# Will this change to a Trainium2 kernel pass its check?

The kernel runs 3 model parts in a row (tinyllama, hgrn, minicpm2) on the 8 cores of one Trainium2 chip. It is written with Tile and Bass and kept as a source tree under src/, which a build step joins into one file. The check builds it, runs it in the instruction-level simulator with the race detector on, and compares the outputs with a reference. The source before the change passes.

## The change

~~~diff
--- a/src/common/consts.py
+++ b/src/common/consts.py
@@ -9,12 +9,13 @@
     ("warm", 1024, FIRST, LAST),
     ("turn", 256, FIRST, "attn"),
     ("mask", 256, FIRST, "attn"),
-    ("landing", 8192, "up2", LAST, 2),
-    ("vec_rows", 256, FIRST, "qkv"),
+    ("landingy0A", 8192, "up2", "qkv3"), ("landingy0B", 8192, "up2", "qkv3"),
+    ("landingy1A", 8192, "tail", LAST), ("landingy1B", 8192, "tail", LAST), ("landingy2", 6144, "tail", LAST),
+    ("vec_rows", 256, FIRST, "proj"),
     ("vec", 34 * 4, FIRST, LAST),
     ("tiny", 64, FIRST, LAST, 48),
     ("sums", 768, "proj", "proj3", 3),
-    ("sums_all", 768, "proj", "tail", 4),
+    ("sums_all", 768, FIRST, "proj3", 4),
     ("pre", 1536, "upA", "proj3", 3),
     ("side", 384, "upA", "proj3", 3),
     ("lift", 384, "upA", "proj3", 2),
@@ -42,8 +43,4 @@
     t = cx.tile("mask", [128, 128], BF16)
     nc.gpsimd.memset(t[:], 0.0)
     nc.gpsimd.affine_select(out=t[:], in_=t[:], compare_op=ALU.is_ge, fill=MASKED, base=0, pattern=[[-1, 128]], channel_multiplier=1)
-def landings(cx):
-    cx.live["landings"] = [cx.tile("landing", [128, 4096], BF16) for _ in range(2)]
-    for t in cx["landings"]:
-        cx.nc.gpsimd.memset(t[:], 0.0)
 
--- a/src/common/exchange.py
+++ b/src/common/exchange.py
@@ -3,69 +3,67 @@
 from src.common.ctx import F32
 GROUPS = [list(range(8))]
 ARMS = 256
-RING = 48
-LOOSE = 2
+SLOTS = 64
 ROWS = "R p f -> S p R f"
-TO_RANK0 = "rank0"
 class Exchange:
-    def __init__(self, cx, order):
-        self.cx, self.order, self.at, self.unread = cx, order, -1, {}
+    def __init__(self, cx, groups):
+        self.cx, self.groups, self.at, self.todo, self.unread = cx, groups, -1, [], {}
         self._open_next()
     def _open_next(self):
         self.at += 1
-        if self.at == len(self.order):
+        if self.at == len(self.groups):
             return
-        cx, (name, stream, tiles) = self.cx, self.order[self.at]
-        self._settle(stream)
-        if stream == TO_RANK0:
-            cx["landings"].reverse()
-            landing = [cx["landings"][0][:]]
-        else:
-            landing = [cx.tile(buffer, shape, dtype, chunk)[:] for buffer, chunk, shape, dtype in tiles]
-        slots = RING if self.at == 0 else 4 if len(tiles) > 1 else 2
-        self.opening = cx.tc.collective(replica_groups=GROUPS, shared_outs=landing, sems=slots, stream=stream, alternate_barrier_sems=stream == TO_RANK0)
+        cx, group = self.cx, self.groups[self.at]
+        self.todo = [name for name, _ in group]
+        self._settle()
+        landing = [cx.tile(buffer, shape, dtype, chunk)[:] for _, tiles in group for buffer, chunk, shape, dtype in tiles]
+        slots = SLOTS if self.at == 0 else 2 * len(landing)
+        self.opening = cx.tc.collective(replica_groups=GROUPS, shared_outs=landing, sems=slots, stream=f"group{self.at % 2}")
         self.cc = self.opening.__enter__()
         self.free = list(self.cc.sems)
-    def _close(self):
-        self.opening.__exit__(None, None, None)
-        self._open_next()
-    def _settle(self, stream):
-        old = list(self.unread)[:-LOOSE] if len(self.unread) > LOOSE else []
-        for key in [*old, *(k for k in self.unread if k[0] == stream)]:
-            if key in self.unread:
-                cc, slot, count, sources = self.unread.pop(key)
-                cc.wait_inc(slot, count, acquire_for_writing=sources, block_collective=True)
+        for name in self.todo:
+            if "landing" + name in cx.live:
+                cx.nc.vector.memset(cx["landing" + name][:], 0.0)
+    def _sent(self, name):
+        assert self.todo.pop(0) == name, name
+        if not self.todo:
+            self.opening.__exit__(None, None, None)
+            self._open_next()
+    def _settle(self, loose=2):
+        for key in list(self.unread)[: max(len(self.unread) - loose, 0)]:
+            cc, slot, count, sources = self.unread.pop(key)
+            cc.wait_inc(slot, count, acquire_for_writing=sources, block_collective=True)
     def finish(self):
-        for key in list(self.unread):
-            self._settle(key[0])
+        self._settle(0)
     def send(self, name, parts, form="repeat", last=True):
-        assert self.order[self.at][0] == name, (self.order[self.at], name)
+        assert self.todo[0] == name, (self.todo, name)
+        self._settle(6)
         cc, arrived, read = self.cc, self.free.pop(), self.free.pop()
         total = 0
         for dst, src, pattern in parts:
             total += cc.remote_dma_broadcast_einops(dst, src, remote_sem=arrived, local_sem=read, **{form: pattern})
         cc.wait_inc(arrived, total, acquire=[dst for dst, _, _ in parts])
         count = len(parts) * self.cx.nc.gpsimd.remote_dma_broadcast_local_sem_inc
-        self.unread[self.order[self.at][1], name, last] = (cc, read, count, [src for _, src, _ in parts])
+        self.unread[name, last] = (cc, read, count, [src for _, src, _ in parts])
         if last:
-            self._close()
+            self._sent(name)
     def send_192(self, name, full, half, sent_full, sent_half):
         self.send(name, [(full, sent_full, ROWS), (half[0:64, 1:9], sent_half, ROWS), (half[64:128, 0:8], sent_half, ROWS)])
     def send_words(self, name, dst, src):
         self.send(name, [(dst[:].bitcast(F32), src[:].bitcast(F32), ROWS)])
     def send_to_rank0(self, name, shape, src):
-        assert self.order[self.at][0] == name, (self.order[self.at], name)
-        cx, cc = self.cx, self.cc
+        assert self.todo[0] == name, (self.todo, name)
+        cx, cc, arrived = self.cx, self.cc, self.free.pop()
         rows, width = shape
-        dst = cx["landings"][0][:rows, : 8 * width].rearrange("p (r f) -> p r f", r=8)
+        dst = cx["landing" + name][:rows, : 8 * width].rearrange("p (r f) -> p r f", r=8)
         for arm in cx.tc.SwitchCoreId([mybir.EngineType.Pool], n=ARMS):
             rank = arm.logical % 8
             peer = _route(arm, rank, 0)
-            cc.remote_dma(dst[:, rank], src, remote_sem=cc.sems[0], pid=peer.peer_pid, routing_id=peer.peer_routing_id, dma_engine_mask=peer.peer_dma_mask)
+            cc.remote_dma(dst[:, rank], src, remote_sem=arrived, pid=peer.peer_pid, routing_id=peer.peer_routing_id, dma_engine_mask=peer.peer_dma_mask)
             if rank == 0:
                 engines = sum(bin(_route(arm, r, 0).peer_dma_mask).count("1") for r in range(8))
-                cc.wait_inc(cc.sems[0], engines, acquire=[dst])
-        self._close()
+                cc.wait_inc(arrived, engines, acquire=[dst])
+        self._sent(name)
         return dst
 def _route(arm, sender, receiver):
     return get_cc_xor_peer_info(arm.logical - arm.logical % 8 + sender, sender ^ receiver, node_id_4=arm.node_id_4)
--- a/src/hgrn/plan.py
+++ b/src/hgrn/plan.py
@@ -8,9 +8,9 @@
     ("keep", 768, "gatesA", "gatesB", 4), ("leave", 768, "gatesA", "gatesB", 2), ("feed", 768, "gatesA", "gatesB", 4),
     ("lift2", 768, "gatesA", "gatesB", 2), ("side2", 384, "gatesA", "gatesB", 4), ("trail", 768, "gatesA", "gatesB", 4),
     ("z", 384, "gatesA", "tail", 4), ("z_full", 3072, "upB", "proj2B"), ("z_half", 3456, "upB", "proj2B"),
-    ("xn2", 1536, "downB", "proj3", 2), ("xg2", 768, "downB", "qkv3", 2), ("xg2_all", 6144, "gatesA", "proj3", 2),
+    ("xn2", 1536, "downB", "proj3", 2), ("xg2", 768, "downB", "qkv3", 2), ("xg2_allA", 6144, "gatesA", "proj3"), ("xg2_allB", 6144, "up2", "proj3"),
     ("row4", 768, "mid", "proj3", 2), ("hid2", 1536, "mid", "proj3", 3),
-    ("part2", 6144, "up2", "up3", 2), ("recv2", 6144, "gatesB", "proj3", 2),
+    ("part2", 6144, "up2", "up3", 2), ("recv2A", 6144, "up2", "proj3"), ("recv2T", 768, "tail", "proj3"), ("recv2D", 5376, "tail", "proj3"),
     ("y1", 1536, "up2", "fin3"), ("x3", 100, "tail", "mix"), ("x3_all", 832, "tail", "qkv3"),
 ]
 def rows_192(name):
@@ -32,13 +32,11 @@
 def _half(c):
     every = [128, 8, 2 * c.n]
     return {
-        "z": ("z" + c.name, c.name, [("z_full", c.name, [128, 8, c.n], BF16), ("z_half", c.name, [128, 9, c.n], BF16)]),
-        "xg2": ("xg2" + c.name, c.name, [("xg2_all", c.name, every, BF16), ("sums_all", "xg2" + c.name, [8, c.n], F32)]),
-        "y1": ("y1" + c.name, "rank0", []),
+        "z": [("z_full", c.name, [128, 8, c.n], BF16), ("z_half", c.name, [128, 9, c.n], BF16)],
+        "xg2": [("xg2_all", c.name, every, BF16), ("sums_all", "xg2" + c.name, [8, c.n], F32)],
+        "y1": [("landing", "y1" + c.name, [128, 4096], BF16)],
     }
-def _part(c, stream):
-    return ("part2" + c.name, stream, [("recv2", c.name, [128, 8, 2 * c.n], BF16)])
-EXCHANGES = {name + c.name: item for c in (A, B) for name, item in _half(c).items()}
-EXCHANGES |= {"part2A": _part(A, "A"), "part2T": _part(TAIL, "T"), "part2D": _part(BODY, "B")}
-EXCHANGES["x3"] = ("x3", "T", [("x3_all", "", [128, 8, 50], BF16)])
+EXCHANGES = {name + c.name: tiles for c in (A, B) for name, tiles in _half(c).items()}
+EXCHANGES |= {"part2" + c.name: [("recv2", c.name, [128, 8, 2 * c.n], BF16)] for c in (A, TAIL, BODY)}
+EXCHANGES["x3"] = [("x3_all", "", [128, 8, 50], BF16)]
 
--- a/src/minicpm2/plan.py
+++ b/src/minicpm2/plan.py
@@ -9,8 +9,8 @@
     ("qz", 1880, "up2", "scores"), ("own3", 48, "up2", "mix"), ("spread3", 48, "mix", "mix"),
     ("p3", 1284, "scores", "mix"), ("pT3", 720, "mix", "mix"), ("p_new", 144, "up2", "mix"),
     ("m4", 768, "mix", "mix"), ("mA", 48, "mix", "fin3"), ("mB", 48, "mix", "fin3"),
-    ("m_full", 384, "tail", "proj3"), ("m_half", 432, "tail", "proj3"),
-    ("xn3", 192, "proj3", "proj3"), ("sq3", 96, "proj3", "proj3"), ("x4", 100, "proj3", "fin3"), ("x4_all", 832, "qkv3", "fin3"),
+    ("m_full", 384, "tail", "proj3"), ("m_half", 448, "tail", "proj3"),
+    ("xn3", 192, "proj3", "proj3"), ("sq3", 96, "proj3", "proj3"), ("x4", 100, "proj3", "fin3"), ("x4_all", 832, "tail", "fin3"),
     ("h4", KT * 24 * 2, "up3", "up3"), ("side3", 960, "up3", "up3"), ("hid3", 960, "up3", "up3"), ("hidT3", 192, "up3", "up3"),
     ("part3", 768, "up3", "fin3"), ("y2", 768, "fin3", "fin3"),
 ]
@@ -30,12 +30,12 @@
     Load("wq3", "up2", "qkv3", by_ktiles(KT, 320, 12, lambda ins: [(at, ins["minicpm2_w_" + x]) for at, x in ((0, "q"), (192, "k"), (256, "v"))])),
     Load("v_past", "gatesB", "mix", _past("minicpm2_v_past")),
     Load("wp3", "upA", "proj3", rows_192("minicpm2_w_o_own")),
-    Load("wgu3", "qkv3", "up3", by_ktiles(KT, 960, 3, lambda ins: [(0, ins["minicpm2_w_gate"]), (480, ins["minicpm2_w_up"])])),
+    Load("wgu3", "scores", "up3", by_ktiles(KT, 960, 3, lambda ins: [(0, ins["minicpm2_w_gate"]), (480, ins["minicpm2_w_up"])])),
     Load("wd3", "mix", "up3", [([120, 4, 1536], _down)]),
 ]
 EXCHANGES = {
-    "m": ("m", "T", [("m_full", "", [128, 8, SEQS], BF16), ("m_half", "", [128, 9, SEQS], BF16)]),
-    "x4": ("x4", "T", [("x4_all", "", [128, 8, 50], BF16)]),
-    "y2": ("y2", "rank0", []),
+    "m": [("m_full", "", [128, 8, SEQS], BF16), ("m_half", "", [128, 9, SEQS], BF16)],
+    "x4": [("x4_all", "", [128, 8, 50], BF16)],
+    "y2": [("landing", "y2", [128, 8 * 384], BF16)],
 }
 
--- a/src/schedule.py
+++ b/src/schedule.py
@@ -11,9 +11,9 @@
 LOADS = p1.LOADS + p2.LOADS + p3.LOADS
 BUFFERS = consts.BUFFERS + p1.BUFFERS + p2.BUFFERS + p3.BUFFERS + [b for load in LOADS for b in load.buffers()]
 EXCHANGES = p1.EXCHANGES | p2.EXCHANGES | p3.EXCHANGES
-ORDER = (
-    "mixA", "mixB", "xg1A", "xg1B", "part1A", "y0gA", "zA", "xg2A", "part1B", "y0gB", "zB", "part2A", "xg2B",
-    "y0A", "part2T", "y0B", "x3", "m", "part2D", "y1A", "x4", "y1B", "y2",
+GROUPS = (
+    ("mixA", "mixB", "xg1A", "xg1B"), ("part1A",), ("y0gA",), ("zA",), ("xg2A", "part1B"), ("y0gB",), ("zB",),
+    ("part2A", "xg2B", "y0A", "y0B"), ("part2T", "x3", "m", "part2D", "y1A", "x4", "y1B", "y2"),
 )
 ORDERED = {getattr(mybir.EngineType, e) for e in ("PE", "Activation", "DVE", "Pool", "SP")}
 ANY = tuple(range(7))
@@ -37,18 +37,18 @@
     inputs.load(cx)
     inputs.load_small(cx)
     vectors.load(cx)
-    cx.stream.feed("wo1", "wgu1")
-    cx.exchange = Exchange(cx, [EXCHANGES[name] for name in ORDER])
+    cx.stream.feed("wo1", "wgu1", "wd1")
+    cx.exchange = Exchange(cx, [[(name, EXCHANGES[name]) for name in group] for group in GROUPS])
 def tinyllama(cx):
     qkv1.run(cx)
     consts.build(cx)
+    attention.run(cx, {1: lambda: attention.send(cx, A), 2: lambda: attention.send(cx, B)})
     vectors.turn(cx)
     gates.prepare(cx)
-    attention.run(cx, {1: lambda: attention.send(cx, A), 2: lambda: attention.send(cx, B)})
     go(project1.run(cx, A, 0), project1.run(cx, B, 1))
     up, scale = mlp1.up_by_rows(cx, A), mlp1.row(cx, A)
     cx.stream.hold(some(up, 1))
-    cx.stream.feed("wd1", "wg2", "wp2", "k_past", "wd2", "wp3")
+    cx.stream.feed("wg2", "wp2", "k_past", "wd2", "wp3")
     some(up, 6)
     some(scale, 1)
     some(up, 3)
@@ -92,7 +92,6 @@
     cx.stream.hold(some(gated, 1))
     cx.stream.feed("v_past")
     go(gated, scan.run(cx, B))
-    consts.landings(cx)
     qkv3.prepare(cx)
     go(up, mlp2.down(cx, A, ANY))
     projected = project2.run(cx, B, 6)
@@ -103,7 +102,7 @@
     go(projected, turning)
     tail, scale = mlp2.up(cx, TAIL, B, ANY, early=True), mlp2.row(cx, B)
     some(tail, 1)
-    go(scale, finish1.store(cx, A, 6), tail, mlp2.down(cx, TAIL, ANY), finish1.store(cx, B, 5))
+    go(scale, finish1.store(cx, A, 6), finish1.store(cx, B, 5), tail, mlp2.down(cx, TAIL, ANY))
 def minicpm2(cx):
     body = (unit for stage in (mlp2.up(cx, BODY, B, (0, 1, 2)), mlp2.down(cx, BODY, (0, 1, 2))) for unit in stage)
     go(finish2.reduce(cx, A, A, 6))
@@ -111,10 +110,10 @@
     go(finish2.reduce(cx, TAIL, B, 6))
     some(body, 1)
     asking = qkv3.run(cx)
-    cx.stream.hold(some(asking, 1))
-    cx.stream.feed("wgu3")
+    some(asking, 1)
     some(body, 1)
     go(asking)
+    cx.stream.feed("wgu3")
     scored = scores.run(cx)
     some(scored, 1)
     some(body, 1)
--- a/src/tinyllama/attention.py
+++ b/src/tinyllama/attention.py
@@ -1,55 +1,54 @@
-from src.common import matmul, softmax, transpose
+from src.common import softmax, transpose
 from src.common.ctx import BF16, F32
 from src.common.exchange import ROWS
 from src.tinyllama import qkv
 from src.tinyllama.config import HEADS, TT
-LAG_NORM, LAG_FLIP, LAG_MIX = 1, 2, 4
+LAG_FLIP, LAG_MIX = 1, 2
 def run(cx, after):
-    items = [(t, head) for t in range(TT) for head in range(HEADS)]
-    cx.live["mix_banks"] = [None] * (HEADS // 2)
+    items = [(t, pair) for t in range(TT) for pair in range(HEADS // 2)]
+    cx.live["mix_banks"] = [cx.bank([128, 384], F32, (4 + pair,)) for pair in range(HEADS // 2)]
     p, pT = {}, {}
+    qkv.tile(cx, 0)
     for n in range(len(items) + LAG_MIX):
         if n < len(items):
-            t, head = items[n]
-            if n == 0:
-                qkv.tile(cx, 0)
-            p[n] = _weights(cx, t, head)
-            matmul.keep_warm(cx, 512 if t < 2 else 256, 7)
-            if head == 1 and t + 1 < TT:
+            t, pair = items[n]
+            p[n] = _weights(cx, t, pair)
+            if pair == 0 and t + 1 < TT:
                 qkv.tile(cx, t + 1)
-        if 0 <= n - LAG_NORM < len(items):
-            weights, total = p[n - LAG_NORM]
-            softmax.normalise(cx, weights, total)
         if 0 <= n - LAG_FLIP < len(items):
-            pT[n - LAG_FLIP] = _flip(cx, p.pop(n - LAG_FLIP)[0], *items[n - LAG_FLIP])
+            pT[n - LAG_FLIP] = [_flip(cx, weights, total, items[n - LAG_FLIP][0]) for weights, total in p.pop(n - LAG_FLIP)]
         if 0 <= n - LAG_MIX:
-            t, head = items[n - LAG_MIX]
-            _mix(cx, pT.pop(n - LAG_MIX), t, head)
-            if head == HEADS - 1 and t in after:
+            t, pair = items[n - LAG_MIX]
+            _mix(cx, pT.pop(n - LAG_MIX), t, pair)
+            if pair == HEADS // 2 - 1 and t in after:
                 after[t]()
-def _weights(cx, t, head):
-    nc, at, keys = cx.nc, (head % 2) * 64, (t + 1) * 128
-    ps = cx.bank([128, keys], F32, (0, 1, 6))
-    q, k = cx["qT"][at : at + 64, head // 2, t * 128 : keys], cx["kT"][at : at + 64, :keys]
-    nc.tensor.matmul(ps[:], lhsT=q, rhs=k, start=True, stop=False)
-    nc.tensor.matmul(ps[:, t * 128 :], lhsT=cx["ident"][:], rhs=cx["mask"][:], start=False, stop=True)
-    p = cx.tile("p", [128, keys], BF16)
-    return p[:], softmax.exponents(cx, ps[:], p[:])
-def _flip(cx, p, t, head):
+def _weights(cx, t, pair):
+    nc, keys, out = cx.nc, (t + 1) * 128, []
+    banks = [cx.bank([128, keys], F32, (0, 1, 6)) for _ in range(2)]
+    for side, ps in enumerate(banks):
+        at = side * 64
+        q, k = cx["qT"][at : at + 64, pair, t * 128 : keys], cx["kT"][at : at + 64, :keys]
+        nc.tensor.matmul(ps[:], lhsT=q, rhs=k, start=True, stop=False)
+    for ps in banks:
+        nc.tensor.matmul(ps[:, t * 128 :], lhsT=cx["ident"][:], rhs=cx["mask"][:], start=False, stop=True)
+    for ps in banks:
+        p = cx.tile("p", [128, keys], BF16)
+        out.append((p[:], softmax.exponents(cx, ps[:], p[:])))
+    return out
+def _flip(cx, p, total, t):
     nc = cx.nc
+    softmax.normalise(cx, p, total)
     ps = cx.bank([128, t + 1, 128], BF16, (2, 3))
     for j in range(t + 1):
         transpose.to_bank(cx, ps[:, j, :], [(0, p[:, j * 128 : j * 128 + 128])])
     pT = cx.tile("pT", [128, t + 1, 128], BF16)
     nc.scalar.copy(pT[:], ps[:])
     return pT
-def _mix(cx, pT, t, head):
-    if t == 0 and head % 2 == 0:
-        cx["mix_banks"][head // 2] = cx.bank([128, 384], F32, (4 + head // 2,))
-    at = (head % 2) * 64
-    out = cx["mix_banks"][head // 2][at : at + 64, t * 128 : t * 128 + 128]
-    for j in range(t + 1):
-        cx.nc.tensor.matmul(out, lhsT=cx["v"][:, j, :], rhs=pT[:, j, :], start=j == 0, stop=j == t)
+def _mix(cx, both, t, pair):
+    for side, pT in enumerate(both):
+        out = cx["mix_banks"][pair][side * 64 : side * 64 + 64, t * 128 : t * 128 + 128]
+        for j in range(t + 1):
+            cx.nc.tensor.matmul(out, lhsT=cx["v"][:, j, :], rhs=pT[:, j, :], start=j == 0, stop=j == t)
 def send(cx, chunk):
     nc = cx.nc
     mixT = cx.tile("mixT", [128, 2, chunk.n], BF16)
--- a/src/tinyllama/plan.py
+++ b/src/tinyllama/plan.py
@@ -10,9 +10,9 @@
     ("qT", 1536, "qkv", "attn"), ("kT", 768, "qkv", "attn"), ("v", 384, "qkv", "attn"),
     ("p", 768, "attn", "attn", 5), ("pT", 768, "attn", "attn", 6),
     ("mixT", 768, "attn", "upA", 2), ("mix_all", 6144, "in", "proj", 2),
-    ("xn1", 1536, "proj", "mid", 2), ("xg1", 768, "proj", "upB", 2), ("xg1_allA", 6144, "attn", "upA"), ("xg1_allB", 6144, "attn", "upB"),
+    ("xn1", 1536, "proj", "mid", 2), ("xg1", 768, "proj", "upB", 2), ("xg1_allA", 6144, "in", "upA"), ("xg1_allB", 6144, "in", "upB"),
     ("row2", 768, "upA", "upB", 2), ("hid1A", 2304, "upA", "upB"), ("hid1B", 2304, "upA", "downB"),
-    ("part1", 6144, "upA", "gatesB"), ("recv1", 6144, "proj", "mid"),
+    ("part1", 6144, "upA", "gatesB"), ("recv1A", 6144, "proj", "upB"), ("recv1B", 6144, "gatesA", "mid"),
     ("y0", 768, "upB", "tail", 2), ("y0g", 768, "upB", "up2", 2), ("y0g_all", 6144, "upA", "gatesB"),
 ]
 def _p_major(name, chunk):
@@ -33,7 +33,7 @@
     Load("wq", "in", "qkv", [([128, 4, 256], _p_major("tinyllama_w_q", 4)(k)) for k in range(0, KT, 4)]),
     Load("wo1", "in", "proj", by_ktiles(KT, 256, 8, lambda ins: [(0, ins["tinyllama_w_o"])])),
     Load("wgu1", "in", "upB", by_ktiles(KT, 2 * HIDDEN + 64, 2, lambda ins: [(0, ins["tinyllama_w_gate"]), (HIDDEN + 64, ins["tinyllama_w_up"])])),
-    Load("wd1", "upA", "downB", _down + [([128, 1, 2048], _down_last, _pad)]),
+    Load("wd1", "in", "downB", _down + [([128, 1, 2048], _down_last, _pad)]),
 ]
 def join_ends(cx, piece):
     t = cx.stream.arrived["wgu1"][piece]
@@ -41,11 +41,11 @@
 def _half(c):
     every = [128, 8, 2 * c.n]
     return {
-        "mix": ("mix" + c.name, c.name, [("mix_all", c.name, every, BF16)]),
-        "xg1": ("xg1" + c.name, c.name, [("xg1_all", c.name, every, BF16), ("sums_all", "xg1" + c.name, [8, c.n], F32)]),
-        "part1": ("part1" + c.name, c.name, [("recv1", c.name, every, BF16)]),
-        "y0g": ("y0g" + c.name, c.name, [("y0g_all", c.name, every, BF16), ("sums_all", "y0g" + c.name, [8, c.n], F32)]),
-        "y0": ("y0" + c.name, "rank0", []),
+        "mix": [("mix_all", c.name, every, BF16)],
+        "xg1": [("xg1_all", c.name, every, BF16), ("sums_all", "xg1" + c.name, [8, c.n], F32)],
+        "part1": [("recv1", c.name, every, BF16)],
+        "y0g": [("y0g_all", c.name, every, BF16), ("sums_all", "y0g" + c.name, [8, c.n], F32)],
+        "y0": [("landing", "y0" + c.name, [128, 4096], BF16)],
     }
-EXCHANGES = {name + c.name: item for c in (A, B) for name, item in _half(c).items()}
+EXCHANGES = {name + c.name: tiles for c in (A, B) for name, tiles in _half(c).items()}
 
--- a/src/tinyllama/qkv.py
+++ b/src/tinyllama/qkv.py
@@ -1,4 +1,4 @@
-from src.common import matmul, norm, transpose
+from src.common import norm, transpose
 from src.common.ctx import ALU, BF16, F32
 from src.tinyllama import inputs
 from src.tinyllama.config import D, KT, TT
@@ -13,12 +13,12 @@
     for k in range(KT):
         if k == 4:
             inputs.spread(cx)
+        if k == 11:
+            _tables(cx)
         for ps, w in zip(banks, weights):
             nc.tensor.matmul(ps[:], lhsT=w(k), rhs=cx["h1"][:, k, :], start=k == 0, stop=k == KT - 1)
-    matmul.keep_warm(cx, 4096, 0)
     kv, q0, q1 = banks
     raw_kv, raw_q = cx.tile("raw_kv", [128, 384], BF16), cx.tile("raw_q", [128, 2, 384], BF16)
-    _tables(cx)
     nc.scalar.mul(raw_kv[0:64], kv[0:64], 0.125)
     nc.vector.tensor_copy(raw_q[:, 0, :], q0[:])
     nc.scalar.copy(raw_q[:, 1, :], q1[:])
~~~

## Review

The diff moves sums_all to start at FIRST, lengthens vec_rows to proj, and places vectors.turn after attention.run. The first hunk is in src/common/consts.py. Which buffers does the file declare, with which sizes and lifetimes, and which tiles do build and the mask code write?

~~~text
$ cat -n src/common/consts.py | sed -n '1,50p'
1	from src.common.ctx import ALU, BF16, F32
2	from src.common.timeline import FIRST, LAST
3	MASKED = -(2.0**100)
4	BUFFERS = [
5	    ("ident", 256, FIRST, LAST),
6	    ("ident32", 512, FIRST, LAST),
7	    ("ones32", 512, FIRST, LAST),
8	    ("ones", 2, FIRST, LAST),
9	    ("warm", 1024, FIRST, LAST),
10	    ("turn", 256, FIRST, "attn"),
11	    ("mask", 256, FIRST, "attn"),
12	    ("landing", 8192, "up2", LAST, 2),
13	    ("vec_rows", 256, FIRST, "qkv"),
14	    ("vec", 34 * 4, FIRST, LAST),
15	    ("tiny", 64, FIRST, LAST, 48),
16	    ("sums", 768, "proj", "proj3", 3),
17	    ("sums_all", 768, "proj", "tail", 4),
18	    ("pre", 1536, "upA", "proj3", 3),
19	    ("side", 384, "upA", "proj3", 3),
20	    ("lift", 384, "upA", "proj3", 2),
21	    ("sq", 768, "proj", "tail", 2),
22	    ("y_own", 1024, "up2", LAST, 2),
23	]
24	def _diagonal(nc, t, value, base, columns):
25	    nc.gpsimd.affine_select(out=t, in_=t, compare_op=ALU.not_equal, fill=value, base=base, pattern=[[-1, columns]], channel_multiplier=1)
26	def identity(cx, name, dtype):
27	    t = cx.tile(name, [128, 128], dtype)
28	    cx.nc.gpsimd.memset(t[:], 0.0)
29	    _diagonal(cx.nc, t[:], 1.0, 0, 128)
30	def warm(cx):
31	    cx.nc.vector.memset(cx.tile("warm", [128, 512], BF16)[:], 0.0)
32	def build(cx):
33	    nc = cx.nc
34	    nc.vector.memset(cx.tile("ones32", [128, 128], F32)[:], 1.0)
35	    nc.vector.memset(cx.tile("ones", [128, 1], BF16)[:], 1.0)
36	    t = cx.tile("turn", [128, 128], BF16)
37	    nc.gpsimd.memset(t[:], 0.0)
38	    for block in range(4):
39	        up = block % 2 == 0
40	        _diagonal(nc, t[:, block * 32 : block * 32 + 32], -1.0 if up else 1.0, -32 * block + (-32 if up else 32), 32)
41	    nc.vector.memset(cx.tile("ones_row", [1, 192], BF16)[:], 1.0)
42	    t = cx.tile("mask", [128, 128], BF16)
43	    nc.gpsimd.memset(t[:], 0.0)
44	    nc.gpsimd.affine_select(out=t[:], in_=t[:], compare_op=ALU.is_ge, fill=MASKED, base=0, pattern=[[-1, 128]], channel_multiplier=1)
45	def landings(cx):
46	    cx.live["landings"] = [cx.tile("landing", [128, 4096], BF16) for _ in range(2)]
47	    for t in cx["landings"]:
48	        cx.nc.gpsimd.memset(t[:], 0.0)
~~~

The declarations show vec_rows with 256 bytes ending at qkv before the change, turn and mask ending at attn, and sums_all with 4 buffers. The schedule hunk moves vectors.turn(cx) behind attention.run. Which tiles does src/common/vectors.py read and write in load and turn, and which values does only turn produce?

~~~text
$ cat -n src/common/vectors.py | sed -n '1,60p'
1	from concourse import bass
2	from src.common.ctx import BF16, F32
3	ROWS = {
4	    "tinyllama_g_m": 0, "hgrn_g_a": 2, "hgrn_g_m": 4, "hgrn_b_u": 6, "hgrn_b_f": 8, "minicpm2_g_a": 10, "minicpm2_g_m": 22,
5	}
6	COUNT = 34
7	OWNED = ("hgrn_g_a", "hgrn_g_m")
8	def load(cx):
9	    nc = cx.nc
10	    t = cx.tile("vec_rows", [COUNT, 128], BF16)
11	    nc.vector.memset(t[:], 0.0)
12	    for name, row in ROWS.items():
13	        v = cx.ins[name]
14	        v = v[bass.ds((cx.pid % 6) * 256, 256)] if name in OWNED else v[:]
15	        queue = nc.sync if name in OWNED else nc.scalar
16	        full = v.shape[0] // 128
17	        queue.dma_start(out=t[row : row + full, :], in_=v[: full * 128].rearrange("(r c) -> r c", c=128))
18	        if v.shape[0] % 128:
19	            queue.dma_start(out=t[row + full : row + full + 1, : v.shape[0] % 128], in_=v[full * 128 :].rearrange("(r c) -> r c", r=1))
20	    b = cx.tile("bias_o", [1, 256], BF16)
21	    nc.sync.dma_start(out=b[:], in_=cx.ins["hgrn_b_o"][bass.ds((cx.pid % 6) * 256, 256)].unsqueeze(0))
22	def turn(cx):
23	    nc, t = cx.nc, cx["vec_rows"]
24	    ps = cx.bank([128, COUNT], BF16, (7,))
25	    nc.tensor.transpose(ps[:], t[:], cx["ident"][:COUNT, :COUNT])
26	    nc.vector.tensor_copy(cx.tile("vec", [128, COUNT], F32)[:], ps[:])
27	def columns(cx, name, count):
28	    return cx["vec"][:, ROWS[name] : ROWS[name] + count]
29	def column(cx, name, n=0):
30	    at = ROWS[name] + n
31	    return cx["vec"][:, at : at + 1]
~~~

vectors.turn transposes vec_rows through bank 7 and makes vec, which columns and column read. The diff also moves _tables(cx) in src/tinyllama/qkv.py inside the k loop. Which banks, tiles and engines do _tables and the q and k code there use?

~~~text
$ cat -n src/tinyllama/qkv.py | sed -n '1,80p'
1	from src.common import matmul, norm, transpose
2	from src.common.ctx import ALU, BF16, F32
3	from src.tinyllama import inputs
4	from src.tinyllama.config import D, KT, TT
5	BANKS = (4, 5, 6)
6	def run(cx):
7	    nc = cx.nc
8	    inputs.join_kv(cx)
9	    for t in range(TT):
10	        inputs.turn(cx, t)
11	    banks = [cx.bank([128, 384], F32, (b,)) for b in BANKS]
12	    weights = [lambda k: cx["wkv"][:, k, :], *(lambda k, m=m: cx.stream.ktile("wq", k)[:, m * 128 : m * 128 + 128] for m in range(2))]
13	    for k in range(KT):
14	        if k == 4:
15	            inputs.spread(cx)
16	        for ps, w in zip(banks, weights):
17	            nc.tensor.matmul(ps[:], lhsT=w(k), rhs=cx["h1"][:, k, :], start=k == 0, stop=k == KT - 1)
18	    matmul.keep_warm(cx, 4096, 0)
19	    kv, q0, q1 = banks
20	    raw_kv, raw_q = cx.tile("raw_kv", [128, 384], BF16), cx.tile("raw_q", [128, 2, 384], BF16)
21	    _tables(cx)
22	    nc.scalar.mul(raw_kv[0:64], kv[0:64], 0.125)
23	    nc.vector.tensor_copy(raw_q[:, 0, :], q0[:])
24	    nc.scalar.copy(raw_q[:, 1, :], q1[:])
25	    nc.vector.tensor_copy(raw_kv[64:128], kv[64:128])
26	    cx.tile("qT", [128, 2, 384], BF16), cx.tile("kT", [128, 384], BF16), cx.tile("v", [128, TT, 64], BF16)
27	def _tables(cx):
28	    scale = cx.live["scale1"] = norm.scale_columns(cx, cx["sums1"][:], D)
29	    row = norm.row_broadcast(cx, scale, "row1", (7,))
30	    cx.live["tables"] = [cx.tile("turned", [128, 384], F32) for _ in range(2)]
31	    for ps, out in zip(cx["angle_banks"], cx["tables"]):
32	        cx.nc.vector.tensor_tensor(out=out[:], in0=ps[:], in1=row[:], op=ALU.mult)
33	def tile(cx, t):
34	    nc, tokens = cx.nc, slice(t * 128, t * 128 + 128)
35	    kv, q, qT, kT = cx["raw_kv"], cx["raw_q"], cx["qT"], cx["kT"]
36	    _rotate(cx, kv[0:64, tokens].unsqueeze(1), tokens, kT[0:64, tokens].unsqueeze(1))
37	    nc.scalar.copy(kT[64:128, tokens], kT[0:64, tokens])
38	    _rotate(cx, q[:, :, tokens], tokens, qT[:, :, tokens])
39	    ps = cx.bank([128, 64], BF16, (7,))
40	    transpose.to_bank(cx, ps, [(0, kv[64:128, tokens])])
41	    nc.vector.tensor_scalar(out=cx["v"][:, t, :], in0=ps[:], scalar1=cx["scale1"][:, t : t + 1], scalar2=None, op0=ALU.mult)
42	def _rotate(cx, raw, tokens, out):
43	    nc, (n, m, width) = cx.nc, raw.shape
44	    cos, sin = (x[:n, tokens].unsqueeze(1).to_broadcast([n, m, width]) for x in cx["tables"])
45	    swapped = cx.bank([128, m, width], F32, (7,))
46	    nc.tensor.matmul(swapped[:n], lhsT=cx["turn"][:n, :n], rhs=raw, start=True, stop=True)
47	    straight, crossed = cx.tile("rot", [128, m, width], F32), cx.tile("rot", [128, m, width], F32)
48	    nc.gpsimd.tensor_tensor(out=straight[:n], in0=raw, in1=cos, op=ALU.mult)
49	    nc.vector.tensor_tensor(out=crossed[:n], in0=swapped[:n], in1=sin, op=ALU.mult)
50	    nc.vector.tensor_tensor(out=out, in0=straight[:n], in1=crossed[:n], op=ALU.add)
~~~

The diff splits recv1 and changes lifetimes in src/tinyllama/plan.py. Which tiles hold the tables, what sizes and lifetimes do they and their neighbours carry, and which loads are live with them?

~~~text
$ cat -n src/tinyllama/plan.py | sed -n '1,52p'
1	from src.common.chunks import A, B
2	from src.common.ctx import BF16, F32
3	from src.common.stream import Load, by_ktiles
4	from src.tinyllama.config import HIDDEN, KT
5	BUFFERS = [
6	    ("x", 4096, "in", "qkv", 3), ("x_own", 1536, "in", "proj"), ("junk", 4096, "in", "qkv"), ("h1", 12288, "in", "qkv"),
7	    ("sums1", 12, "in", "qkv"), ("gain1", 32, "in", "qkv"), ("wkv", 4096, "in", "qkv"),
8	    ("angles", 768, "in", "qkv", 2), ("turned", 1536, "qkv", "attn", 2), ("row1", 1536, "qkv", "qkv"),
9	    ("raw_kv", 768, "qkv", "attn"), ("raw_q", 1536, "qkv", "attn"), ("rot", 1024, "attn", "attn", 6),
10	    ("qT", 1536, "qkv", "attn"), ("kT", 768, "qkv", "attn"), ("v", 384, "qkv", "attn"),
11	    ("p", 768, "attn", "attn", 5), ("pT", 768, "attn", "attn", 6),
12	    ("mixT", 768, "attn", "upA", 2), ("mix_all", 6144, "in", "proj", 2),
13	    ("xn1", 1536, "proj", "mid", 2), ("xg1", 768, "proj", "upB", 2), ("xg1_allA", 6144, "attn", "upA"), ("xg1_allB", 6144, "attn", "upB"),
14	    ("row2", 768, "upA", "upB", 2), ("hid1A", 2304, "upA", "upB"), ("hid1B", 2304, "upA", "downB"),
15	    ("part1", 6144, "upA", "gatesB"), ("recv1", 6144, "proj", "mid"),
16	    ("y0", 768, "upB", "tail", 2), ("y0g", 768, "upB", "up2", 2), ("y0g_all", 6144, "upA", "gatesB"),
17	]
18	def _p_major(name, chunk):
19	    def piece(k):
20	        def fill(ins, t):
21	            return [(t[:], ins[name].rearrange("(p kt) n -> p kt n", kt=KT)[:, k : k + chunk])]
22	        return fill
23	    return piece
24	def _kv_piece(ins, t):
25	    return [(t[:, i], ins["tinyllama_w_" + x].rearrange("(p kt) n -> p kt n", kt=KT)) for i, x in enumerate("kv")]
26	def _down_last(ins, t):
27	    return [(t[0:64, 0], ins["tinyllama_w_down"][640:704])]
28	def _pad(nc, t):
29	    nc.vector.memset(t[64:128, 0], 0.0)
30	_down = by_ktiles(5, 2048, 2, lambda ins: [(0, ins["tinyllama_w_down"][0:640])])
31	LOADS = [
32	    Load("wkv_raw", "in", "qkv", [([128, 2, KT, 64], _kv_piece)]),
33	    Load("wq", "in", "qkv", [([128, 4, 256], _p_major("tinyllama_w_q", 4)(k)) for k in range(0, KT, 4)]),
34	    Load("wo1", "in", "proj", by_ktiles(KT, 256, 8, lambda ins: [(0, ins["tinyllama_w_o"])])),
35	    Load("wgu1", "in", "upB", by_ktiles(KT, 2 * HIDDEN + 64, 2, lambda ins: [(0, ins["tinyllama_w_gate"]), (HIDDEN + 64, ins["tinyllama_w_up"])])),
36	    Load("wd1", "upA", "downB", _down + [([128, 1, 2048], _down_last, _pad)]),
37	]
38	def join_ends(cx, piece):
39	    t = cx.stream.arrived["wgu1"][piece]
40	    cx.nc.scalar.copy(t[:, :, HIDDEN : HIDDEN + 64], t[:, :, 2 * HIDDEN :])
41	def _half(c):
42	    every = [128, 8, 2 * c.n]
43	    return {
44	        "mix": ("mix" + c.name, c.name, [("mix_all", c.name, every, BF16)]),
45	        "xg1": ("xg1" + c.name, c.name, [("xg1_all", c.name, every, BF16), ("sums_all", "xg1" + c.name, [8, c.n], F32)]),
46	        "part1": ("part1" + c.name, c.name, [("recv1", c.name, every, BF16)]),
47	        "y0g": ("y0g" + c.name, c.name, [("y0g_all", c.name, every, BF16), ("sums_all", "y0g" + c.name, [8, c.n], F32)]),
48	        "y0": ("y0" + c.name, "rank0", []),
49	    }
50	EXCHANGES = {name + c.name: item for c in (A, B) for name, item in _half(c).items()}
~~~

qkv.py lines 27-32 show _tables using bank 7, the angle_banks and sums1; line 46 reads the turn tile, and plan.py shows recv1 and xg1_allA lifetimes. Hazards open: the new landing memset after __enter__, banks 7 and angles, overlapping lifetimes, engine order. What does src/schedule.py emit, and where is the Exchange opened?

~~~text
$ cat -n src/schedule.py | sed -n '1,80p'
1	from concourse import bass, mybir
2	from src.common import arena, consts, matmul, vectors
3	from src.common.chunks import A, B, BODY, TAIL
4	from src.common.ctx import BF16, F32, Ctx
5	from src.common.exchange import Exchange
6	from src.common.stream import Stream
7	from src.common.weave import run as go, some
8	from src.tinyllama import plan as p1, inputs, qkv as qkv1, attention, project as project1, mlp as mlp1, finish as finish1
9	from src.hgrn import plan as p2, gates, scan, project as project2, mlp as mlp2, finish as finish2
10	from src.minicpm2 import plan as p3, cache, qkv as qkv3, scores, mix, project as project3, mlp as mlp3, finish as finish3
11	LOADS = p1.LOADS + p2.LOADS + p3.LOADS
12	BUFFERS = consts.BUFFERS + p1.BUFFERS + p2.BUFFERS + p3.BUFFERS + [b for load in LOADS for b in load.buffers()]
13	EXCHANGES = p1.EXCHANGES | p2.EXCHANGES | p3.EXCHANGES
14	ORDER = (
15	    "mixA", "mixB", "xg1A", "xg1B", "part1A", "y0gA", "zA", "xg2A", "part1B", "y0gB", "zB", "part2A", "xg2B",
16	    "y0A", "part2T", "y0B", "x3", "m", "part2D", "y1A", "x4", "y1B", "y2",
17	)
18	ORDERED = {getattr(mybir.EngineType, e) for e in ("PE", "Activation", "DVE", "Pool", "SP")}
19	ANY = tuple(range(7))
20	def run(tc, ins, outs):
21	    places = arena.solve(BUFFERS)
22	    with tc.tile_pool(name="arena", bufs=1) as sbuf, tc.psum_pool(name="banks", bufs=1) as psum:
23	        cx = Ctx(tc, dict(ins), outs, sbuf, psum, places)
24	        owned = bass.ds((cx.pid % 6) * 256, 256)
25	        for name in ("hgrn_w_o", "minicpm2_w_o"):
26	            cx.ins[name + "_own"] = cx.ins[name][:, owned]
27	        cx.stream = Stream(cx, LOADS)
28	        with tc.manual_schedule(engines=ORDERED):
29	            start(cx)
30	            hgrn(cx, tinyllama(cx))
31	            minicpm2(cx)
32	            cx.exchange.finish()
33	def start(cx):
34	    consts.warm(cx)
35	    consts.identity(cx, "ident", BF16)
36	    consts.identity(cx, "ident32", F32)
37	    inputs.load(cx)
38	    inputs.load_small(cx)
39	    vectors.load(cx)
40	    cx.stream.feed("wo1", "wgu1")
41	    cx.exchange = Exchange(cx, [EXCHANGES[name] for name in ORDER])
42	def tinyllama(cx):
43	    qkv1.run(cx)
44	    consts.build(cx)
45	    vectors.turn(cx)
46	    gates.prepare(cx)
47	    attention.run(cx, {1: lambda: attention.send(cx, A), 2: lambda: attention.send(cx, B)})
48	    go(project1.run(cx, A, 0), project1.run(cx, B, 1))
49	    up, scale = mlp1.up_by_rows(cx, A), mlp1.row(cx, A)
50	    cx.stream.hold(some(up, 1))
51	    cx.stream.feed("wd1", "wg2", "wp2", "k_past", "wd2", "wp3")
52	    some(up, 6)
53	    some(scale, 1)
54	    some(up, 3)
55	    go(scale)
56	    some(up, 4)
57	    scale, down = mlp1.row(cx, B), mlp1.down(cx, A, ANY)
58	    some(scale, 1)
59	    go(up)
60	    up = mlp1.up(cx, B, early=True)
61	    some(up, 1)
62	    go(scale)
63	    some(up, 1)
64	    go(down)
65	    return up
66	def hgrn(cx, up):
67	    summed = finish1.reduce(cx, A, 6)
68	    some(up, 2)
69	    some(summed, 1)
70	    some(up, 1)
71	    go(summed)
72	    go(up)
73	    cx.stream.feed("wgu2", count=3)
74	    p2.join_ends(cx)
75	    go(gates.run(cx, A, (0, 1, 2, 3, 4)), scan.run(cx, A))
76	    down, projected = mlp1.down(cx, B, ANY), project2.run(cx, A, 6)
77	    some(down, 6)
78	    cx.stream.hold(some(projected, 1))
79	    cx.stream.feed("wgu2")
80	    some(down, 1)
~~~

Exchange._open_next in the diff calls cx.tc.collective with shared_outs and memsets the group's landing tiles after __enter__. Which files and lines of the library define collective, shared_outs and its opening barrier?

~~~text
$ grep -rnE 'def collective|shared_outs|alternate_barrier_sems|block_collective' lib/concourse
(library or docs, not printed)
~~~

qkv.py line 31 names angle_banks, and the diff makes _tables run at k equal to 11 while banks 4, 5 and 6 accumulate. Which lines read or write angle_banks, sums1, angles or the tile vec_rows?

~~~text
$ grep -rnE 'angle_banks|sums1|gain1|"angles"|def tile|def bank|def spread|sums_all|columns?\(cx|"row1"|keep_warm|vec_rows' src
src/main.py:7:def tile_stack_tinyllama_hgrn_minicpm2_kernel(tc, ins, outs):
src/minicpm2/qkv.py:23:    return h, norm.scale_columns(cx, sums[:], D)
src/schedule.py:126:    matmul.keep_warm(cx, 8192, 3)
src/schedule.py:128:    matmul.keep_warm(cx, 6144, 3)
src/common/norm.py:4:def scale_columns(cx, sums, dim):
src/common/norm.py:37:    scale = scale_columns(cx, ps[:], dim)
src/common/ctx.py:11:    def tile(self, name, shape, dtype, chunk=""):
src/common/ctx.py:25:    def bank(self, shape, dtype, ring):
src/common/consts.py:13:    ("vec_rows", 256, FIRST, "qkv"),
src/common/consts.py:17:    ("sums_all", 768, "proj", "tail", 4),
src/common/vectors.py:10:    t = cx.tile("vec_rows", [COUNT, 128], BF16)
src/common/vectors.py:23:    nc, t = cx.nc, cx["vec_rows"]
src/common/vectors.py:27:def columns(cx, name, count):
src/common/vectors.py:29:def column(cx, name, n=0):
src/common/matmul.py:9:def keep_warm(cx, columns, bank):
src/common/residual.py:13:    g = vectors.columns(cx, gain, 2).unsqueeze(2).to_broadcast([128, 2, n])
src/common/residual.py:24:    cx.exchange.send(name + chunk.name, [(cx["sums_all" + name + chunk.name][:], sums[:], "R p f -> S (R p) f")])
src/tinyllama/inputs.py:7:    nc.sync.dma_start(out=cx.tile("gain1", [128, KT], BF16)[:], in_=cx.ins["tinyllama_g_a"].rearrange("(p kt) -> p kt", kt=KT))
src/tinyllama/inputs.py:17:        a = cx.tile("angles", [128, TT, 4, 32], BF16)
src/tinyllama/inputs.py:23:def spread(cx):
src/tinyllama/inputs.py:24:    cx.live["angle_banks"] = []
src/tinyllama/inputs.py:31:        cx["angle_banks"].append(ps)
src/tinyllama/inputs.py:44:        gain = cx["gain1"][:, g : g + 4].unsqueeze(2).to_broadcast([128, 4, 128])
src/tinyllama/inputs.py:46:    sums = cx["sums1"] if t else cx.tile("sums1", [128, TT], F32)
src/tinyllama/mlp.py:9:    return norm.gathered_row(cx, cx["sums_allxg1" + chunk.name][:], chunk.groups, D, "row2", (7,), chunk.name)
src/tinyllama/plan.py:7:    ("sums1", 12, "in", "qkv"), ("gain1", 32, "in", "qkv"), ("wkv", 4096, "in", "qkv"),
src/tinyllama/plan.py:8:    ("angles", 768, "in", "qkv", 2), ("turned", 1536, "qkv", "attn", 2), ("row1", 1536, "qkv", "qkv"),
src/tinyllama/plan.py:45:        "xg1": ("xg1" + c.name, c.name, [("xg1_all", c.name, every, BF16), ("sums_all", "xg1" + c.name, [8, c.n], F32)]),
src/tinyllama/plan.py:47:        "y0g": ("y0g" + c.name, c.name, [("y0g_all", c.name, every, BF16), ("sums_all", "y0g" + c.name, [8, c.n], F32)]),
src/tinyllama/attention.py:17:            matmul.keep_warm(cx, 512 if t < 2 else 256, 7)
src/tinyllama/qkv.py:18:    matmul.keep_warm(cx, 4096, 0)
src/tinyllama/qkv.py:28:    scale = cx.live["scale1"] = norm.scale_columns(cx, cx["sums1"][:], D)
src/tinyllama/qkv.py:29:    row = norm.row_broadcast(cx, scale, "row1", (7,))
src/tinyllama/qkv.py:31:    for ps, out in zip(cx["angle_banks"], cx["tables"]):
src/tinyllama/qkv.py:33:def tile(cx, t):
src/hgrn/gates.py:7:    cx.nc.vector.tensor_scalar(out=half[:], in0=vectors.columns(cx, "hgrn_b_f", 2), scalar1=1.5, scalar2=0.5, op0=ALU.add, op1=ALU.mult)
src/hgrn/gates.py:12:    scale = norm.gathered_row(cx, cx["sums_ally0g" + chunk.name][:OWNERS], chunk.groups, D, "row3", (7,), chunk.name)
src/hgrn/gates.py:40:    nc.vector.scalar_tensor_tensor(out=feed[:], in0=lift[:], scalar=vectors.column(cx, "hgrn_b_u", n)[:rows], in1=leave[:], op0=ALU.add, op1=ALU.mult)
src/hgrn/mlp.py:6:    return norm.gathered_row(cx, cx["sums_allxg2" + whole.name][:OWNERS], whole.groups, D, "row4", (7,), whole.name)
src/hgrn/plan.py:36:        "xg2": ("xg2" + c.name, c.name, [("xg2_all", c.name, every, BF16), ("sums_all", "xg2" + c.name, [8, c.n], F32)]),
~~~

The schedule showed the Exchange opened in start. The diff starts recv2A, xg2_allB and both landingy0 tiles at up2, though the group opens once zB is sent. What do ctx.py and arena.py in src/common do with the place of a tile?

~~~text
$ grep -rnE 'FIRST|LAST|PHASES|release|places|offset|alloc|\bsbuf\b|phase|def |"mid"|return |exchange\.' src/common
src/common/transpose.py:2:def to_bank(cx, ps, blocks, at=0):
src/common/transpose.py:3:    for offset, src in blocks:
src/common/transpose.py:6:        cx.nc.tensor.transpose(ps[at : at + m, offset : offset + k], src, cx["ident"][p : p + k, p : p + k])
src/common/norm.py:4:def scale_columns(cx, sums, dim):
src/common/norm.py:8:    return rsqrt(cx, mean)
src/common/norm.py:9:def rsqrt(cx, x):
src/common/norm.py:21:    return better
src/common/norm.py:22:def row_broadcast(cx, scale, name, ring, chunk=""):
src/common/norm.py:30:    return out
src/common/norm.py:31:def gathered_row(cx, sums, groups, dim, name, ring, chunk):
src/common/norm.py:41:def square_sums(cx, squares, groups, out, ring):
src/common/norm.py:49:def total(cx, parts):
src/common/norm.py:52:    return out
src/common/ctx.py:6:    def __init__(self, tc, ins, outs, sbuf, psum, places):
src/common/ctx.py:8:        self.sbuf, self.psum, self.places = sbuf, psum, places
src/common/ctx.py:11:    def tile(self, name, shape, dtype, chunk=""):
src/common/ctx.py:12:        place = name + chunk if name + chunk in self.places else name
src/common/ctx.py:13:        offset, step, slots = self.places[place]
src/common/ctx.py:20:        t = self.sbuf.tile(list(shape), dtype, offset=offset + (turn % slots) * step, name=f"{name}{turn}")
src/common/ctx.py:22:        return t
src/common/ctx.py:23:    def __getitem__(self, name):
src/common/ctx.py:24:        return self.live[name]
src/common/ctx.py:25:    def bank(self, shape, dtype, ring):
src/common/ctx.py:28:        return self.psum.tile(list(shape), dtype, offset=ring[turn % len(ring)] * BANK, name=f"bank{ring[turn % len(ring)]}")
src/common/arena.py:6:def solve(buffers):
src/common/arena.py:16:        places, top = _place(sorted(rows, key=lambda r: (-weight[r[1]], r[1])))
src/common/arena.py:18:            return places
src/common/arena.py:21:def _place(rows):
src/common/arena.py:22:    placed, places = [], {}
src/common/arena.py:30:        places[name] = (at, step, slots)
src/common/arena.py:31:    return places, max(o + t for o, t, _, _ in placed)
src/common/arena.py:32:def _needed(rows):
src/common/arena.py:33:    return {stage: sum(r[0] for r in rows if r[2] <= n <= r[3]) for stage, n in STAGE.items()}
src/common/stream.py:5:    def __init__(self, name, first, last, pieces):
src/common/stream.py:7:    def buffers(self):
src/common/stream.py:14:        return out
src/common/stream.py:16:    def __init__(self, cx, loads):
src/common/stream.py:20:        self.ring = [cx.tc.alloc_semaphore(f"weights{i}") for i in range(RING)]
src/common/stream.py:21:    def feed(self, *names, count=None):
src/common/stream.py:26:    def hold(self, instruction):
(108 lines in all)
~~~

What happens to slots when two collectives share a stream while a local wait of the earlier one is not yet executed, and who may write shared_outs after opening?

~~~text
$ cat -n lib/concourse/tile.py | sed -n '600,668p'
(library or docs, not printed)
~~~

The grep of src/common printed ctx.py line 20, which places each tile by offset in the arena. In the diff the landing memset follows __enter__. When is the ready signal issued, and does it cover later writes to shared_outs?

~~~text
$ cat -n lib/concourse/tile.py | sed -n '668,732p'
(library or docs, not printed)
~~~

ctx.py line 13 takes offset, step and slots from arena.solve, and line 20 makes the tile there. Lifetimes in the diff move in stage names. In what order do the stages stand, and what limit does the arena apply?

~~~text
$ grep -rnE . src/common/arena.py
1:import random
2:from src.common.timeline import STAGE
3:LIMIT = 207 * 1024
4:ALIGN = 32
5:TRIES = 2000
6:def solve(buffers):
7:    rows = []
8:    for name, size, first, last, *slots in buffers:
9:        step, slots = -(-size // ALIGN) * ALIGN, slots[0] if slots else 1
10:        rows.append((step * slots, name, STAGE[first], STAGE[last], step, slots))
11:    assert len({r[1] for r in rows}) == len(rows), "two buffers share a name"
12:    tops = []
13:    for seed in range(TRIES):
14:        shuffle = random.Random(seed)
15:        weight = {r[1]: r[0] * (r[3] - r[2] + 2) * shuffle.uniform(0.4, 1.0) for r in rows}
16:        places, top = _place(sorted(rows, key=lambda r: (-weight[r[1]], r[1])))
17:        if top <= LIMIT:
18:            return places
19:        tops.append(top)
20:    raise AssertionError(f"no room: {min(tops)}; needed by stage {_needed(rows)}")
21:def _place(rows):
22:    placed, places = [], {}
23:    for total, name, first, last, step, slots in rows:
24:        at = 0
25:        for low, high in sorted((o, o + t) for o, t, f, l in placed if f <= last and first <= l):
26:            if at + total <= low:
27:                break
28:            at = max(at, high)
29:        placed.append((at, total, first, last))
30:        places[name] = (at, step, slots)
31:    return places, max(o + t for o, t, _, _ in placed)
32:def _needed(rows):
33:    return {stage: sum(r[0] for r in rows if r[2] <= n <= r[3]) for stage, n in STAGE.items()}
~~~

The arena places by inclusive stage lifetimes under 207 KiB; the stage order was not in that file. Exchange in the diff memsets the landing after __enter__. Does anything in src/tinyllama/finish.py order a peer's y0A send behind data from rank 0 that follows its memset?

~~~text
$ cat -n src/tinyllama/finish.py | sed -n '1,60p'
1	from src.common import residual
2	from src.common.ctx import ACT, BF16
3	def reduce(cx, chunk, bank):
4	    nc, n = cx.nc, chunk.n
5	    y = cx.tile("y0", [128, 2, n], BF16, chunk.name)
6	    residual.reduce_received(cx, cx["recv1" + chunk.name], cx["xn1" + chunk.name][:], y[:], (bank,))
7	    residual.gather_with_gain(cx, chunk, y[:], "hgrn_g_a", "y0g")
8	    sq = cx.tile("sq", [128, 2, n], BF16, "y0g" + chunk.name)
9	    nc.scalar.activation(out=sq[:], in_=y[:], func=ACT.Square)
10	    yield
11	    residual.send_sums(cx, chunk, "y0g")
12	    yield
13	def store(cx, chunk, bank):
14	    residual.store(cx, "y0", cx["y0" + chunk.name], chunk, cx.outs[0], 8, (bank,))
15	    yield
~~~

The lines of src/tinyllama/finish.py do not settle the question: store at lines 13-14 calls residual.store with the bank it is given, and the residual body was not read. Closed are the ring of sums_all, the vec_rows lifetime and the moved _tables. Open remain the landing memset order, late local waits, the stage order and the arena limit. Does the changed kernel pass the check?

## Verdict

1. The change groups exchanges on two streams, loosens local waits, starts buffers at other stages, moves _tables into the k loop, and moves vectors.turn behind attention. 2. Vectors: vec_rows now lives to proj; its reader is vectors.py:25. The printed readers of vec are residual.py:13 and gates.py:7 and 40. consts.build still precedes attention, so turn and mask exist. 3. _tables (qkv.py:27-32) uses bank 7, while the accumulation uses 4, 5 and 6; turned and row1 start at qkv, where arena.py:25 keeps them off x, h1 and sums1, which end there inclusively. The banks of inputs.spread were not read. 4. sums_all has 4 slots; six tiles take slots 0, 1, 2, 3, 0, 1, so y0gB and xg2B reuse the slots of xg1A and xg1B, likely read much earlier. 5. Weights: p holds at most 4 of 5 tiles, and pT 4 of 6. 6. Largest risk: landing memsets follow __enter__, and a peer could write rank 0 first. Formerly they preceded the opening. Sends of y0A likely follow the row made from rank 0's xg2B sums, which follow its memset; residual.store was not read, so this stays open. 7. Sources with late local waits are likely ordered by later data from peers; open. 8. Arena fit and the stage order were not computed; open. The weight of these falls on a pass.

Forecast: passes.

## The check

~~~text
tile_stack_tinyllama_hgrn_minicpm2.py: 41 modules, 1369 lines
Relative error of output 0 in the simulator: 4.647e-03
Relative error of output 1 in the simulator: 6.338e-03
Relative error of output 2 in the simulator: 6.594e-03
1 passed
~~~

## What the pass rests on

The kernel passed, so the earlier open hazards did not fire. The changed attention keeps the p tiles of two pairs alive at once, as the diff's LAG_FLIP of 1 shows. How does ctx.tile move through the slots of a place, and does it keep or release the former tile there?

~~~text
$ cat -n src/common/ctx.py | sed -n '1,30p'
1	from concourse import mybir
2	BF16, F32, I32 = mybir.dt.bfloat16, mybir.dt.float32, mybir.dt.int32
3	ALU, ACT = mybir.AluOpType, mybir.ActivationFunctionType
4	BANK = 2048
5	class Ctx:
6	    def __init__(self, tc, ins, outs, sbuf, psum, places):
7	        self.tc, self.nc, self.ins, self.outs = tc, tc.nc, ins, outs
8	        self.sbuf, self.psum, self.places = sbuf, psum, places
9	        self.live, self.turns = {}, {}
10	        self.pid = self.nc.sync.partition_id()
11	    def tile(self, name, shape, dtype, chunk=""):
12	        place = name + chunk if name + chunk in self.places else name
13	        offset, step, slots = self.places[place]
14	        turn = self.turns.get(place, 0)
15	        self.turns[place] = turn + 1
16	        size = 2 if dtype == BF16 else 4
17	        for n in shape[1:]:
18	            size *= n
19	        assert size <= step, f"{name}: {size} bytes in a buffer of {step}"
20	        t = self.sbuf.tile(list(shape), dtype, offset=offset + (turn % slots) * step, name=f"{name}{turn}")
21	        self.live[name + chunk] = t
22	        return t
23	    def __getitem__(self, name):
24	        return self.live[name]
25	    def bank(self, shape, dtype, ring):
26	        turn = self.turns.get(ring, 0)
27	        self.turns[ring] = turn + 1
28	        return self.psum.tile(list(shape), dtype, offset=ring[turn % len(ring)] * BANK, name=f"bank{ring[turn % len(ring)]}")
~~~

Tile placement by explicit offset in a pool decides what a reused slot does. Which lines of the libraries describe a tile slot wait, a release, or the offset argument of a pool's tile?

~~~text
$ grep -rnE 'offset|release|overlap|slot' lib/concourse/tile_rust.pyi
(library or docs, not printed)
~~~

The diff changes the p and pT production, and src/tinyllama/attention.py now holds the changed order. In which order do _weights, _flip and _mix read and write the tiles p and pT in one iteration?

~~~text
$ cat -n src/tinyllama/attention.py | sed -n '1,60p'
1	from src.common import softmax, transpose
2	from src.common.ctx import BF16, F32
3	from src.common.exchange import ROWS
4	from src.tinyllama import qkv
5	from src.tinyllama.config import HEADS, TT
6	LAG_FLIP, LAG_MIX = 1, 2
7	def run(cx, after):
8	    items = [(t, pair) for t in range(TT) for pair in range(HEADS // 2)]
9	    cx.live["mix_banks"] = [cx.bank([128, 384], F32, (4 + pair,)) for pair in range(HEADS // 2)]
10	    p, pT = {}, {}
11	    qkv.tile(cx, 0)
12	    for n in range(len(items) + LAG_MIX):
13	        if n < len(items):
14	            t, pair = items[n]
15	            p[n] = _weights(cx, t, pair)
16	            if pair == 0 and t + 1 < TT:
17	                qkv.tile(cx, t + 1)
18	        if 0 <= n - LAG_FLIP < len(items):
19	            pT[n - LAG_FLIP] = [_flip(cx, weights, total, items[n - LAG_FLIP][0]) for weights, total in p.pop(n - LAG_FLIP)]
20	        if 0 <= n - LAG_MIX:
21	            t, pair = items[n - LAG_MIX]
22	            _mix(cx, pT.pop(n - LAG_MIX), t, pair)
23	            if pair == HEADS // 2 - 1 and t in after:
24	                after[t]()
25	def _weights(cx, t, pair):
26	    nc, keys, out = cx.nc, (t + 1) * 128, []
27	    banks = [cx.bank([128, keys], F32, (0, 1, 6)) for _ in range(2)]
28	    for side, ps in enumerate(banks):
29	        at = side * 64
30	        q, k = cx["qT"][at : at + 64, pair, t * 128 : keys], cx["kT"][at : at + 64, :keys]
31	        nc.tensor.matmul(ps[:], lhsT=q, rhs=k, start=True, stop=False)
32	    for ps in banks:
33	        nc.tensor.matmul(ps[:, t * 128 :], lhsT=cx["ident"][:], rhs=cx["mask"][:], start=False, stop=True)
34	    for ps in banks:
35	        p = cx.tile("p", [128, keys], BF16)
36	        out.append((p[:], softmax.exponents(cx, ps[:], p[:])))
37	    return out
38	def _flip(cx, p, total, t):
39	    nc = cx.nc
40	    softmax.normalise(cx, p, total)
41	    ps = cx.bank([128, t + 1, 128], BF16, (2, 3))
42	    for j in range(t + 1):
43	        transpose.to_bank(cx, ps[:, j, :], [(0, p[:, j * 128 : j * 128 + 128])])
44	    pT = cx.tile("pT", [128, t + 1, 128], BF16)
45	    nc.scalar.copy(pT[:], ps[:])
46	    return pT
47	def _mix(cx, both, t, pair):
48	    for side, pT in enumerate(both):
49	        out = cx["mix_banks"][pair][side * 64 : side * 64 + 64, t * 128 : t * 128 + 128]
50	        for j in range(t + 1):
51	            cx.nc.tensor.matmul(out, lhsT=cx["v"][:, j, :], rhs=pT[:, j, :], start=j == 0, stop=j == t)
52	def send(cx, chunk):
53	    nc = cx.nc
54	    mixT = cx.tile("mixT", [128, 2, chunk.n], BF16)
55	    for pair, bank in enumerate(cx["mix_banks"]):
56	        (nc.vector.tensor_copy if pair else nc.scalar.copy)(mixT[:, pair, :], bank[:, chunk.lo : chunk.lo + chunk.n])
57	    cx.exchange.send("mix" + chunk.name, [(cx["mix_all" + chunk.name][:], mixT[:].rearrange("p m t -> p (m t)"), ROWS)])
~~~

ctx.py line 20 reuses a slot by taking a new tile at the same offset; attention.py lines 15-19 make two p tiles before the earlier pair is normalised and transposed. What do the pages in docs say of a later tile that overlaps one still accessed?

~~~text
$ grep -rnE 'offset=|waiting for tile slot|overlap.*tile|tile.*overlap|after (its|the) slot|uninitialized|potentially conflicting|manual_schedule' docs
(library or docs, not printed)
~~~

attention.py line 36 calls softmax.exponents and line 40 softmax.normalise. Which engines do these two functions of src/common/softmax.py use?

~~~text
$ grep -rnE . src/common/softmax.py
1:from concourse import mybir
2:from src.common.ctx import ACT, ALU, F32
3:def exponents(cx, scores, weights):
4:    nc, n = cx.nc, scores.shape[0]
5:    low = cx.tile("tiny", [n, 1], F32)
6:    nc.vector.reduce_max(out=low[:], in_=scores, axis=mybir.AxisListType.X, negate=True)
7:    total = cx.tile("tiny", [n, 1], F32)
8:    nc.scalar.activation(out=weights, in_=scores, func=ACT.Exp, bias=low[:], accum_out=total[:])
9:    return total
10:def normalise(cx, weights, total):
11:    nc = cx.nc
12:    inverse = cx.tile("tiny", [total.shape[0], 1], F32)
13:    nc.vector.reciprocal(inverse[:], total[:])
14:    nc.vector.tensor_scalar(out=weights, in0=weights, scalar1=inverse[:], scalar2=None, op0=ALU.mult)
~~~

softmax.py showed reduce_max, reciprocal and the scaling on the vector engine, and Exp on the scalar engine. The docs listing did not print the whole overlap rule. The moved landing memset is the better candidate. Do cores other than rank 0 depend on it for bytes that no send writes there?

The change removes consts.landings and makes Exchange._open_next fill every landing tile with zeros when its group opens. send_to_rank0 writes only the landing on rank 0, yet the finishing code runs as one program and likely reads the landing on all 8 cores. The arena places these tiles on bytes that other tensors used before. Without the memset the cores other than rank 0 have no write through the landing tensor, so their first read should find unwritten bytes or bytes of another tensor.

~~~diff
--- a/src/common/exchange.py
+++ b/src/common/exchange.py
@@ -23,7 +23,7 @@
         self.free = list(self.cc.sems)
         for name in self.todo:
             if "landing" + name in cx.live:
-                cx.nc.vector.memset(cx["landing" + name][:], 0.0)
+                pass
     def _sent(self, name):
         assert self.todo.pop(0) == name, name
         if not self.todo:
~~~

The build should succeed, and in the simulator workers other than worker 1 should raise on a read of the landing tile for y0A, as potentially conflicting with another tensor or as uninitialized.

~~~text
tile_stack_tinyllama_hgrn_minicpm2.py: 41 modules, 1369 lines
E   concourse.bass_interp.WorkerFailure: Worker process crashed during simulation: 2 (exit code 1), 3 (exit code 1), 4 (exit code 1), 5 (exit code 1), 6 (exit code 1), 7 (exit code 1), 8 (exit code 1)
E   Worker 2 raised RuntimeError: Attempt to read data for sbuf tensor landing0_2226 (id: 325) accessed memory that's potentially conflicting with
E     - xg1_all0_252 (debug: Some(OpDebugInfo(OpDebugInfoData { op_name: None, tensorizer_id: None, filename: Some("tile_stack_tinyllama_hgrn_minicpm2.py"), lineno: Some(30), bass_funcname: Some("common_ctx__Ctx.tile"), kernel_name: Some("test_tile_stack_tinyllama_hgrn_minicpm2:timed_kernel"), 
E     - recv10_1733 (debug: Some(OpDebugInfo(OpDebugInfoData { op_name: None, tensorizer_id: None, filename: Some("tile_stack_tinyllama_hgrn_minicpm2.py"), lineno: Some(30), bass_funcname: Some("common_ctx__Ctx.tile"), kernel_name: Some("test_tile_stack_tinyllama_hgrn_minicpm2:timed_kernel"), 
E     - lift22_2156 (debug: Some(OpDebugInfo(OpDebugInfoData { op_name: None, tensorizer_id: None, filename: Some("tile_stack_tinyllama_hgrn_minicpm2.py"), lineno: Some(30), bass_funcname: Some("common_ctx__Ctx.tile"), kernel_name: Some("test_tile_stack_tinyllama_hgrn_minicpm2:timed_kernel"), 
E     - lift23_2168 (debug: Some(OpDebugInfo(OpDebugInfoData { op_name: None, tensorizer_id: None, filename: Some("tile_stack_tinyllama_hgrn_minicpm2.py"), lineno: Some(30), bass_funcname: Some("common_ctx__Ctx.tile"), kernel_name: Some("test_tile_stack_tinyllama_hgrn_minicpm2:timed_kernel"), 
E    [len(self.mem_ids) = 437]
E   caused by RuntimeError: in instruction I-2869: OpDebugInfo(OpDebugInfoData { op_name: None, tensorizer_id: None, filename: Some("tile_stack_tinyllama_hgrn_minicpm2.py"), lineno: Some(658), bass_funcname: Some("common_residual__store"), kernel_name: Some("test_tile_stack_tinyllama_hgrn_minicpm2:timed_kernel"), 
E   (The other workers' errors are in this exception's `raised`, and on stderr.)
1 failed
~~~

## Why

In the changed src/common/exchange.py, Exchange._open_next zeroes each landing tile of the group with nc.vector.memset, in place of the fill in consts.landings. The changed kernel passed. With that memset replaced by pass, the kernel was built, workers 2 to 8 crashed, and worker 2 raised in common_residual__store on a read of landing0, potentially conflicting with xg1_all0, recv10, lift22 and lift23; worker 1 is not listed. That bears out that this fill is part of what the pass rests on. The runs do not isolate the fill's place after __enter__, the late local waits, the regrouped streams or the new lifetimes. To carry away: the versions that zeroed the landing tiles before common_residual__store read them held, and the version without the zeroing failed at such a read.

Read before the verdict: src/common/consts.py:1-50, src/common/vectors.py:1-60, src/tinyllama/qkv.py:1-80, src/tinyllama/plan.py:1-52, src/schedule.py:1-80, lib/concourse/tile.py:600-668, lib/concourse/tile.py:668-732, src/tinyllama/finish.py:1-60.
